# Will this change to a Trainium2 kernel pass its check?

The kernel runs 3 model parts in a row (mamba780, stable3, mt5d) on the 8 cores of one Trainium2 chip. It is written with Tile and Bass and kept as a source tree under src/, which a build step joins into one file. The check builds it, runs it in the instruction-level simulator with the race detector on, and compares the outputs with a reference. The source before the change passes.

## The change

~~~diff
--- a/src/mt5d/source.py
+++ b/src/mt5d/source.py
@@ -1,16 +1,11 @@
 from src.common.arena import BF16
 from src.mt5d import config as c
 class Source:
-    def __init__(self, g, p, tickets):
-        self.g, self.p, self.tickets, self.count, self.free, self.open = g, p, tickets, 0, {}, g.open
+    def __init__(self, g, p):
+        self.g, self.p, self.count, self.free = g, p, 0, {}
     def turn(self, engines):
         g, p = self.g, self.p
         nc, pe, act, dve = g.nc, g.pe, g.act, g.dve
-        if self.open is not g.open:
-            self.open, self.free, self.tickets = g.open, {}, ()
-        for ticket in self.tickets:
-            nc.tensor.wait_ge(*ticket)
-        self.tickets = ()
         for letter in engines:
             kt, side = self.count, self.count % 2
             ps = g.arena.bank(6 + side, BF16)[:, :c.MEM]
@@ -24,26 +19,26 @@
             self.free[side] = count.sem, count.up(copy(p.mt[:, kt, :], ps))
             self.count += 1
         g.finished(p.mem, p.mt, g.consts.ident, g.arena.pairs[3])
-def project(g, p, ready=()):
-    nc, pe, act, dve = g.nc, g.pe, g.act, g.dve
-    for ticket in ready:
-        nc.tensor.wait_ge(*ticket)
-    for half in range(2):
-        ps = g.arena.bank(6 + half)[:, :c.MEM // 2]
+    def keys(self, g, half):
+        p, nc, pe, act = self.p, g.nc, g.pe, g.act
+        ps = g.arena.bank(7)[:, :c.MEM // 2]
         cols = slice(c.MEM // 2 * half, c.MEM // 2 * (half + 1))
         for kt in range(c.KT):
             last = nc.tensor.matmul(ps, p.wck[:, kt, :], p.mt[:, kt, cols], start=kt == 0, stop=kt == c.KT - 1)
         done = pe.up(last)
         nc.scalar.wait_ge(pe.sem, done)
-        keys = act.up(nc.scalar.copy(p.ckt[:, cols], ps))
-    ps = g.arena.bank(7)[:, :c.MT * c.OWN].rearrange("p (m c) -> p m c", m=c.MT)
-    nc.tensor.wait_ge(act.sem, keys)
-    for m in range(c.MT):
-        for kt in range(c.KT):
-            last = nc.tensor.matmul(ps[:, m, :], p.mt[:, kt, 128 * m:128 * m + 128], p.wcv[:, kt, :], start=kt == 0, stop=kt == c.KT - 1)
-    done = pe.up(last)
-    nc.vector.wait_ge(pe.sem, done)
-    for i, cols in enumerate((slice(0, 64), slice(64, 96))):
-        dve.up(nc.vector.tensor_copy(p.cv[:, :, i, cols], ps[:, :, cols]))
-    g.finished(p.mt, p.wck, p.ckt, p.wcv, p.cv, g.arena.pairs[3])
+        self.kept = act.up(nc.scalar.copy(p.ckt[:, cols], ps))
+        g.finished(p.mt, p.wck, p.ckt, g.arena.pairs[3])
+    def values(self):
+        g, p = self.g, self.p
+        nc, pe, act = g.nc, g.pe, g.act
+        ps = g.arena.bank(7)[:, :c.MT * c.OWN].rearrange("p (m c) -> p m c", m=c.MT)
+        for m in range(c.MT):
+            for kt in range(c.KT):
+                last = nc.tensor.matmul(ps[:, m, :], p.mt[:, kt, 128 * m:128 * m + 128], p.wcv[:, kt, :], start=kt == 0, stop=kt == c.KT - 1)
+        done = pe.up(last)
+        nc.scalar.wait_ge(pe.sem, done)
+        for i, cols in enumerate((slice(0, 64), slice(64, 96))):
+            act.up(nc.scalar.copy(p.cv[:, :, i, cols], ps[:, :, cols]))
+        g.finished(p.mt, p.wcv, p.cv, g.arena.pairs[3])
 
--- a/src/schedule.py
+++ b/src/schedule.py
@@ -55,7 +55,7 @@
     with g.section("mamba out"):
         finish.finish(g, m)
     x.gather(m.y0[:], m.y[:], "R p c -> S p R c")
-    nc.scalar.dma_start(out=by_core(outs[0][:, :]), in_=m.y0[:])
+    nc.gpsimd.dma_start(out=by_core(outs[0][:, :]), in_=m.y0[:])
     with g.section("turn b"):
         turns.turn("ADADADADAD")
 def stable(g, m, s, t, at, x, ins, outs, turns):
@@ -70,6 +70,7 @@
         turns.turn("DADAD")
         project.project(g, s, at, range(2, 5))
         v_loads = s_load.cache(g, s.v[:5], ins["stable3_v_past"])
+        nc.sync.wait_ge(g.pe.sem, at.h_read)
         s_load.out_weights(g, s, ins, at, at.pid)
         nc.sync.wait_ge(*own)
         nc.sync.wait_ge(g.dve.sem, at.h)
@@ -82,13 +83,18 @@
         for n in range(sc.THIRDS):
             scores.scores(g, s, at, turns, n)
             softmax.softmax(g, s, at, n)
-        values.new_weights(g, s, at)
         for n in range(sc.THIRDS):
             values.values(g, s, at, v_loads, n)
+        values.new_weights(g, s, at)
         values.finish(g, s, at)
+        mem = t_load.rows(g, ins, "mem", t.mem)
+        t_load.heads(g, ins, at.pid, ("w_ck", "w_cv"), (t.wck, t.wcv))
     x.gather(s.every[:, :32 * sc.B].rearrange("p (r h b) -> p r h b", r=8, h=sc.HEADS), s.mix[:], "R p h b -> S p R h b")
+    src = source.Source(g, t)
+    with g.section("source"):
+        prepare.prepare(g, t)
+        src.turn("ADADAD")
     with g.section("head out"):
-        prepare.prepare(g, t)
         out.out(g, s, s.y_head, s.x_head, s.wo_head, 2, sc.HEAD_OUT)
         nc.sync.wait_ge(g.pe.sem, g.pe.n)
         t_load.heads(g, ins, at.pid, ("w_q", "w_k", "w_v"), (t.wq, t.wk, t.wv))
@@ -96,27 +102,23 @@
     with g.section("rest out"):
         out.out(g, s, s.y_rest, s.x_rest, s.wo_rest, 4, sc.REST_OUT)
     x.gather(t.rests[:], s.y_rest[:], "R p c -> S p R c")
-    nc.scalar.dma_start(out=by_core(outs[1][:, :768]), in_=t.x[:])
-    nc.scalar.dma_start(out=by_core(outs[1][:, 768:1536]), in_=t.rests[:, :, :sc.MID_OUT])
-    nc.scalar.dma_start(out=by_core(outs[1][:, 1536:]), in_=t.rests[:, :, sc.MID_OUT:])
-def decoder(g, t, at, x, ins, outs):
+    return src
+def decoder(g, t, at, x, ins, outs, src):
     nc = g.nc
     every1, every2 = (e[:].rearrange("p (r t) -> p r t", r=8) for e in (t.every1, t.every2))
     with g.section("own attention"):
         t_norm.norm(g, t, at, t.x, 0)
         nc.sync.wait_ge(g.pe.sem, g.pe.n)
-        mem = t_load.rows(g, ins, "mem", t.mem)
         own_attention.projections(g, t, at)
-        src = source.Source(g, t, mem)
+        src.keys(g, 0)
         own_attention.scores(g, t, at)
+        src.keys(g, 1)
         own_attention.mix(g, t, at)
-        t_load.heads(g, ins, at.pid, ("w_ck", "w_cv"), (t.wck, t.wcv))
         t_load.out_weights(g, ins, "w_o", t.wo)
         t_load.heads(g, ins, at.pid, ("w_cq",), (t.wcq,))
     x.gather(every1, t.mix[:], "R p t -> S p R t")
-    with g.section("source"):
-        src.turn("ADADAD")
-        source.project(g, t, src.free.values())
+    with g.section("source values"):
+        src.values()
     with g.section("cross attention"):
         halves = add_out.add_out(g, t, at, t.every1, t.wo, t.x, t.x1)
         t_norm.norm(g, t, at, t.x1, 1, halves)
@@ -143,6 +145,9 @@
         forward.activate(g, t, at)
         forward.parts(g, t, at)
     x.deal(t.every3[:], t.parts[:], "R p S c -> S p R c")
+    nc.sync.dma_start(out=by_core(outs[1][:, :768]), in_=t.x[:])
+    nc.sync.dma_start(out=by_core(outs[1][:, 768:1536]), in_=t.rests[:, :, :sc.MID_OUT])
+    nc.sync.dma_start(out=by_core(outs[1][:, 1536:]), in_=t.rests[:, :, sc.MID_OUT:])
     with g.section("last"):
         forward.finish(g, t)
     x.gather(t.last[:], t.y[:], "R p c -> S p R c")
@@ -150,10 +155,9 @@
 def run(g, m, s, t, x, ins, outs):
     at = SimpleNamespace(pb={})
     m.g_o = g.vectors.add(ins["mamba780_g_o"])
-    s.gain, s.bias = (g.vectors.add(ins["stable3_" + name]) for name in ("g_a", "b_a"))
     t.gains = [g.vectors.add(ins["mt5d_" + name]) for name in ("g_a", "g_c", "g_m")]
     turns = keys.Keys(g, s)
     mamba(g, m, s, at, x, ins, outs, turns)
-    stable(g, m, s, t, at, x, ins, outs, turns)
-    decoder(g, t, at, x, ins, outs)
+    src = stable(g, m, s, t, at, x, ins, outs, turns)
+    decoder(g, t, at, x, ins, outs, src)
 
--- a/src/stable3/load.py
+++ b/src/stable3/load.py
@@ -3,16 +3,16 @@
 def vectors(p, ins):
     def get(name):
         return ins["stable3_" + name]
-    loads = []
+    loads = [(p.gb, p.gb[:, i, :], get(name).rearrange("(p k) -> p k", k=c.KT)) for i, name in enumerate(("g_a", "b_a"))]
     for i, name in enumerate(("cos", "sin")):
         for s in range(2):
             loads.append((p.turn, p.turn[:, i, c.ROT * s:c.ROT * (s + 1)], get(name)[0:1, :].to_broadcast([c.B, c.ROT])))
     return loads
 def projections(g, p, ins):
     for i, tile in enumerate(p.w):
-        rows = slice(128 * c.GROUP * i, 128 * c.GROUP * (i + 1))
         for j, name in enumerate(("w_q", "w_k", "w_v")):
-            g.stream.load(tile, tile[:, :, c.OWN * j:c.OWN * (j + 1)], ins["stable3_" + name][rows, :].rearrange("(k p) c -> p k c", p=128))
+            rows = ins["stable3_" + name].rearrange("(p k) c -> p k c", k=c.KT)[:, c.GROUP * i:c.GROUP * (i + 1), :]
+            g.stream.load(tile, tile[:, :, c.OWN * j:c.OWN * (j + 1)], rows)
 def cache(g, tiles, source, start=0):
     tickets = []
     for first in range(c.IN_TILE * start, c.IN_TILE * len(tiles), c.IN_LOAD):
--- a/src/stable3/norm.py
+++ b/src/stable3/norm.py
@@ -6,6 +6,7 @@
     nc, k, act, dve, pool = g.nc, g.consts, g.act, g.dve, g.pool
     x = y0[:].rearrange("p r c -> p (r c)")
     at.sin = pool.up(nc.gpsimd.tensor_scalar(p.turn[:, 1, :c.ROT], p.turn[:, 1, :c.ROT], -1.0, None, Alu.mult))
+    at.gain = pool.up(nc.gpsimd.tensor_copy(p.gain[:], p.gb[:]))
     sums = dve.up(nc.vector.tensor_reduce(p.sums[:], x.rearrange("p (i c) -> p i c", i=3), Axis.X, Alu.add))
     nc.vector.wait_ge(dve.sem, sums)
     mean = dve.up(nc.vector.scalar_tensor_tensor(p.sums[:], p.sums[:], 1.0, p.weights[:], Alu.mult, Alu.mult, accum_out=p.mean[:]))
@@ -18,26 +19,27 @@
     log = act.up(nc.scalar.activation(p.log[:], p.var[:], Act.Ln, scale=1.0 / c.D, bias=k.eps6[:]))
     nc.scalar.wait_ge(act.sem, log)
     at.rstd = act.up(nc.scalar.activation(p.rstd[:], p.log[:], Act.Exp, scale=-0.5))
-    g.finished(y0, p.sums, p.weights, p.mean, p.h, p.sq, p.var, p.log, p.rstd, p.turn, k.eps6)
+    g.finished(y0, p.sums, p.weights, p.mean, p.h, p.sq, p.var, p.log, p.rstd, p.turn, p.gain, p.gb, k.eps6)
 def norm(g, p, at, y0):
-    nc, k, pe, act, dve = g.nc, g.consts, g.pe, g.act, g.dve
+    nc, k, pe, act, dve, pool = g.nc, g.consts, g.pe, g.act, g.dve, g.pool
     x = y0[:].rearrange("p r c -> p (r c)")
     nc.vector.wait_ge(act.sem, at.rstd)
-    for third, bank in enumerate((0, 1, 5)):
-        cols = slice(512 * third, 512 * third + 512)
-        h = at.h = dve.up(nc.vector.tensor_scalar(p.h[:, cols], x[:, cols], p.mean[:], p.rstd[:], Alu.add, Alu.mult))
-        nc.tensor.wait_ge(dve.sem, h)
+    for out, cols in ((slice(0, c.INNER), slice(0, c.INNER)), (slice(c.INNER, c.D), slice(0, c.REPEAT))):
+        at.h = dve.up(nc.vector.tensor_scalar(p.h[:, out], x[:, cols], p.mean[:], p.rstd[:], Alu.add, Alu.mult))
+    nc.tensor.wait_ge(dve.sem, at.h)
+    nc.vector.wait_ge(pool.sem, at.gain)
+    nc.scalar.wait_ge(pool.sem, at.gain)
+    for bank, tiles in ((0, range(0, 7)), (1, range(7, 13)), (5, range(13, c.KT))):
         ps = g.arena.bank(bank, BF16)
-        for i in range(4):
-            turned = nc.tensor.transpose(ps[:, 128 * i:128 * i + 128], p.h[:, 512 * third + 128 * i:512 * third + 128 * i + 128], k.ident[:])
-        done = pe.up(turned)
-        engine = nc.scalar if bank == 1 else nc.vector
-        engine.wait_ge(pe.sem, done)
-        for kt in [*range(4 * third, 4 * third + 4), *range(4 * third + 12, min(4 * third + 16, c.KT))]:
-            src, gain, bias = ps[:, 128 * (kt % 12 % 4) + 32:128 * (kt % 12 % 4) + 128], p.gain[:, kt:kt + 1], p.bias[:, kt:kt + 1]
+        for i, kt in enumerate(tiles):
+            turned = nc.tensor.transpose(ps[:, 128 * i:128 * i + 128], p.h[:, kt::c.KT], k.ident[:])
+        at.h_read = pe.up(turned)
+        (nc.scalar if bank == 1 else nc.vector).wait_ge(pe.sem, at.h_read)
+        for i, kt in enumerate(tiles):
+            src, gain, bias = ps[:, 128 * i + 32:128 * i + 128], p.gain[:, 0, kt:kt + 1], p.gain[:, 1, kt:kt + 1]
             if bank == 1:
                 at.ht_act = act.up(nc.scalar.activation(p.ht[:, kt, :], src, Act.Identity, scale=gain, bias=bias))
             else:
                 at.ht_dve = dve.up(nc.vector.tensor_scalar(p.ht[:, kt, :], src, gain, bias, Alu.mult, Alu.add))
-    g.finished(y0, p.mean, p.h, p.rstd, g.vectors.columns, p.ht, k.ident, g.arena.pairs[0], g.arena.pairs[2])
+    g.finished(y0, p.mean, p.h, p.rstd, p.gain, p.ht, k.ident, g.arena.pairs[0], g.arena.pairs[2])
 
--- a/src/stable3/plan.py
+++ b/src/stable3/plan.py
@@ -11,10 +11,10 @@
         self.w = [third.take(f"s_w{i}", [128, c.GROUP, 3 * c.OWN], BF16) for i in range(c.KT // c.GROUP)]
         take(first, "wo_head", [c.HEAD, 32, c.HEAD_OUT], BF16)
         take(first, "wo_rest", [c.HEAD, 32, c.REST_OUT], BF16)
-        take(second, "h", [128, c.INNER], BF16)
+        take(r.first.again(), "h", [128, c.D], BF16)
         take(second, "every", [c.HEAD, 32 * c.B + 32], BF16)
         for name, shape, dtype in (
-            ("turn", [c.B, 2, 2 * c.ROT], BF16),
+            ("gb", [128, 2, c.KT], BF16), ("gain", [128, 2, c.KT], F32), ("turn", [c.B, 2, 2 * c.ROT], BF16),
             ("sums", [128, 3], F32), ("weights", [128, 3], F32), ("mean", [128, 1], F32), ("sq", [128, 2], F32), ("var", [128, 1], F32),
             ("log", [128, 1], F32), ("rstd", [128, 1], F32),
             ("ht", [128, c.KT, c.B], BF16), ("qk", [c.B, 2, c.HEADS, c.HEAD], F32), ("swap", [c.B, 2, c.HEADS, 2, c.ROT], F32),
~~~

## Review

The change moves loads, output copies and the tile h between regions and queues. src/schedule.py is to show the order of sections, loads and waits before the change.

~~~text
$ cat -n src/schedule.py | sed -n '1,80p'
1	from types import SimpleNamespace
2	from concourse import mybir
3	import concourse.bass as bass
4	from src.common import consts
5	from src.common.tables import EXP_TANH, LOG_EXP, switch
6	from src.mamba780 import conv, decay, finish, gate, links, mix
7	from src.mamba780 import load as m_load
8	from src.mamba780 import norm as m_norm
9	from src.mt5d import add_out, cross_attention, forward, own_attention, prepare, source
10	from src.mt5d import load as t_load
11	from src.mt5d import norm as t_norm
12	from src.stable3 import config as sc
13	from src.stable3 import keys, masks, out, project, queries, scores, softmax, values
14	from src.stable3 import load as s_load
15	from src.stable3 import norm as s_norm
16	Engine = mybir.EngineType
17	ORDERED = {Engine.PE, Engine.Activation, Engine.DVE, Engine.Pool}
18	INT32 = mybir.dt.int32
19	def by_core(columns):
20	    return columns.rearrange("t (r c) -> t r c", r=8)
21	def mamba(g, m, s, at, x, ins, outs, turns):
22	    nc = g.nc
23	    with g.section("mamba in"):
24	        m_load.first(g, m, ins, at)
25	        at.early = g.stream.vectors("m_early", nc.scalar, m_load.early(m, ins))
26	        m_load.pair(g, m, ins, at)
27	        at.pid = nc.sync.partition_id()
28	        at.late = g.stream.vectors("m_late", nc.sync, m_load.late(m, ins, at.pid))
29	        m_load.weights(g, m, ins, at, at.pid)
30	        at.rows = g.stream.vectors("rows", nc.sync, g.vectors.loads)
31	        g.stream.vectors("s_vectors", nc.sync, s_load.vectors(s, ins))
32	        s_load.cache(g, s.k, ins["stable3_k_past"])
33	        s_load.projections(g, s, ins)
34	        switch(g, LOG_EXP)
35	        at.ready = consts.build(g)
36	        at.cleared = links.clear(g, m)
37	        masks.masks(g, s, at)
38	        m_norm.norm(g, m, at)
39	        decay.steps(g, m, at)
40	        switch(g, EXP_TANH)
41	        conv.diagonals(g, m, at)
42	        at.pair = conv.conv(g, m, at, m.w_pair, at.w_pair, (3, 2), (4, 5))
43	        decay.fade(g, m, at)
44	        links.links(g, m, at)
45	        at.val = conv.conv(g, m, at, m.w_val, at.w_val, (0, 3), (6, 7))
46	        links.weighted(g, m, at)
47	        at.vectors = g.vectors.turn(g, at.rows, 2)
48	        gate.gate(g, m, at)
49	        mix.mix(g, m, at)
50	        mix.parts(g, m, at)
51	        switch(g, LOG_EXP)
52	    x.deal(m.every[:].bitcast(INT32), m.mine[:].bitcast(INT32), "R p S c -> S p R c")
53	    with g.section("turn a"):
54	        turns.turn("ADADADADAD")
55	    with g.section("mamba out"):
56	        finish.finish(g, m)
57	    x.gather(m.y0[:], m.y[:], "R p c -> S p R c")
58	    nc.scalar.dma_start(out=by_core(outs[0][:, :]), in_=m.y0[:])
59	    with g.section("turn b"):
60	        turns.turn("ADADADADAD")
61	def stable(g, m, s, t, at, x, ins, outs, turns):
62	    nc = g.nc
63	    with g.section("attention"):
64	        own = s_load.residual(g, s, m.y0, nc.gpsimd.partition_id())
65	        s_norm.stats(g, s, at, m.y0)
66	        turns.turn("DA")
67	        s_norm.norm(g, s, at, m.y0)
68	        turns.turn("ADA")
69	        project.project(g, s, at, range(0, 2))
70	        turns.turn("DADAD")
71	        project.project(g, s, at, range(2, 5))
72	        v_loads = s_load.cache(g, s.v[:5], ins["stable3_v_past"])
73	        s_load.out_weights(g, s, ins, at, at.pid)
74	        nc.sync.wait_ge(*own)
75	        nc.sync.wait_ge(g.dve.sem, at.h)
76	        v_loads += s_load.cache(g, s.v, ins["stable3_v_past"], 5)
77	        values.clear(g, s, at)
78	        project.keep_values(g, s, at)
79	        project.turn(g, s, at)
80	        queries.queries(g, s, at)
~~~

The first part of src/schedule.py showed the mamba part and the start of stable. The tile h moves from the region named second to r.first.again(). Which tiles does src/stable3/plan.py place in which regions, and in which order?

~~~text
$ cat -n src/stable3/plan.py | sed -n '1,50p'
1	from src.common.arena import BF16, F32
2	from src.stable3 import config as c
3	class Plan:
4	    def __init__(self, r):
5	        def take(region, name, shape, dtype):
6	            tensor = region.take("s_" + name, shape, dtype)
7	            setattr(self, name, tensor)
8	        keys, values, first, second, third = (x.again() for x in (r.keys, r.values, r.first, r.second, r.third))
9	        self.k = [keys.take(f"s_k{i}", [128, c.IN_TILE, c.ROW], BF16) for i in range(c.B // c.IN_TILE)]
10	        self.v = [values.take(f"s_v{i}", [128, c.IN_TILE, c.ROW], BF16) for i in range(c.B // c.IN_TILE)]
11	        self.w = [third.take(f"s_w{i}", [128, c.GROUP, 3 * c.OWN], BF16) for i in range(c.KT // c.GROUP)]
12	        take(first, "wo_head", [c.HEAD, 32, c.HEAD_OUT], BF16)
13	        take(first, "wo_rest", [c.HEAD, 32, c.REST_OUT], BF16)
14	        take(second, "h", [128, c.INNER], BF16)
15	        take(second, "every", [c.HEAD, 32 * c.B + 32], BF16)
16	        for name, shape, dtype in (
17	            ("turn", [c.B, 2, 2 * c.ROT], BF16),
18	            ("sums", [128, 3], F32), ("weights", [128, 3], F32), ("mean", [128, 1], F32), ("sq", [128, 2], F32), ("var", [128, 1], F32),
19	            ("log", [128, 1], F32), ("rstd", [128, 1], F32),
20	            ("ht", [128, c.KT, c.B], BF16), ("qk", [c.B, 2, c.HEADS, c.HEAD], F32), ("swap", [c.B, 2, c.HEADS, 2, c.ROT], F32),
21	            ("q", [c.B, c.OWN], BF16), ("v_new", [c.B, c.OWN], BF16), ("s_new", [c.B, c.HEADS], F32),
22	            ("qt", [c.HEAD, c.HEADS, c.B], BF16), ("shift", [c.HEAD, 320], BF16),
23	            ("new", [128, c.THIRDS], F32), ("top", [128, c.THIRDS], F32), ("shift_by", [128, c.THIRDS], F32), ("total", [128, c.THIRDS], F32),
24	            ("p_new", [128, c.THIRDS], F32), ("inverse", [128, c.THIRDS], F32),
25	            ("by_seq", [c.B, 32], F32),
26	            ("third", [c.B, c.THIRDS], F32),
27	            ("by_pair", [128, 32], F32),
28	            ("by_head", [128, c.HEADS], F32),
29	            ("x_head", [c.B, c.HEAD_OUT], BF16), ("x_rest", [c.B, c.REST_OUT], BF16),
30	        ):
31	            take(r.rest, name, shape, dtype)
32	        work = r.third.again()
33	        for name, shape, dtype in (
34	            ("product", [c.B, c.HEADS, c.HEAD], F32), ("s_spread", [c.B, c.HEADS, 32], F32), ("qb", [128, 12, c.B // 2, c.HEADS], BF16),
35	            ("st", [128, c.THIRDS, c.PAST], F32), ("e", [128, c.THIRDS, c.PAST], BF16), ("p", [128, c.THIRDS, c.PAST], BF16),
36	            ("pb", [128, c.THIRDS, c.LOW, 32, c.HEADS], BF16), ("p_spread", [128, c.THIRDS, 32], F32),
37	            ("new_diag", [c.B, c.HEADS, c.B], BF16), ("mix", [c.HEAD, c.HEADS, c.B], BF16),
38	            ("y_head", [c.B, c.HEAD_OUT], BF16), ("y_rest", [c.B, c.REST_OUT], BF16),
39	        ):
40	            take(work, name, shape, dtype)
41	        self.spare = work
~~~

The lines of src/schedule.py so far do not show where regions are made. Which files of src/ define or call again(), take( or the regions, and so decide what h now shares bytes with?

~~~text
$ grep -rnE 'again\(|def take|Region|regions' src
src/stable3/plan.py:5:        def take(region, name, shape, dtype):
src/stable3/plan.py:8:        keys, values, first, second, third = (x.again() for x in (r.keys, r.values, r.first, r.second, r.third))
src/stable3/plan.py:32:        work = r.third.again()
src/mamba780/plan.py:6:        work = r.values.again()
src/mamba780/plan.py:7:        def take(region, name, shape, dtype):
src/mamba780/plan.py:10:        first, second = r.first.again(), r.second.again()
src/mamba780/plan.py:33:        inbox = r.values.again(55040)
src/common/arena.py:5:class Region:
src/common/arena.py:8:    def again(self, skip=0):
src/common/arena.py:9:        return Region(self.arena, self.start + skip, self.end)
src/common/arena.py:10:    def take(self, name, shape, dtype, owner=None):
src/common/arena.py:27:            setattr(self, name, Region(self, start, end))
src/common/consts.py:7:        def take(name, shape, dtype):
src/mt5d/plan.py:5:        def take(region, name, shape, dtype):
src/mt5d/plan.py:7:        keys, values = r.keys.again(), r.values.again()
~~~

The mt5d tiles may overlap what stable still reads, since mem, wck and wcv are now loaded inside stable. Where does src/mt5d/plan.py place mem, mt, wck, wcv, rests and their neighbours?

~~~text
$ cat -n src/mt5d/plan.py | sed -n '1,60p'
1	from src.common.arena import BF16, F32
2	from src.mt5d import config as c
3	class Plan:
4	    def __init__(self, r, spare):
5	        def take(region, name, shape, dtype):
6	            setattr(self, name, region.take("t_" + name, shape, dtype))
7	        keys, values = r.keys.again(), r.values.again()
8	        for name, shape in (
9	            ("wq", [128, c.KT, c.QK]), ("wk", [128, c.KT, c.QK]), ("wv", [128, c.KT, c.OWN]), ("wo", [c.OWN, 8, c.D]),
10	            ("mem", [128, c.MT, c.D]), ("wck", [128, c.KT, c.QK]), ("wcv", [128, c.KT, c.OWN]), ("wcq", [128, c.KT, c.QK]),
11	            ("wco", [c.OWN, 8, c.D]), ("wg", [128, c.KT, c.HID]), ("wu", [128, c.KT, c.HID]), ("wd", [128, c.HT, c.D]),
12	            ("x", [c.T, 8, c.OWN]), ("every1", [c.OWN, 8 * c.T]), ("every2", [c.OWN, 8 * c.T]),
13	            ("every3", [c.T, 8, c.OWN]), ("last", [c.T, 8, c.OWN]), ("rests", [c.T, 8, 224]),
14	        ):
15	            take(keys, name, shape, BF16)
16	        for name, shape in (
17	            ("qt", [128, 2, c.T]),
18	            ("v", [c.T, 2, c.OWN]),
19	            ("cv", [128, c.MT, 2, c.OWN]),
20	            ("hide", [c.T, 2, c.T]),
21	        ):
22	            take(spare, name, shape, BF16)
23	        for name, shape, dtype in (
24	            ("junk", [c.T, c.D], BF16), ("ssq", [c.T, 1], F32), ("log", [c.T, 1], F32), ("rstd", [c.T, 1], F32), ("rdiag", [c.T, c.T], F32),
25	            ("rb", [128, c.T], F32), ("xt", [128, c.KT, c.T], BF16), ("kt", [128, c.T], BF16),
26	            ("top", [c.T, 2], F32), ("tops", [c.T, 4], F32), ("bias", [c.T, 2], F32), ("total", [c.T, 2], F32), ("totals", [c.T, 4], F32), ("inverse", [c.T, 2], F32),
27	            ("e", [c.T, 2, c.T], BF16), ("p", [c.T, 2, c.T], BF16), ("pt", [c.T, 2 * c.T], BF16), ("mix", [c.OWN, c.T], BF16),
28	            ("mt", [128, c.KT, c.MEM], BF16), ("ckt", [128, c.MEM], BF16), ("ce", [c.T, 2, c.MEM], BF16), ("cp", [c.T, 2, c.MEM], BF16),
29	            ("cpt", [128, 2, c.MT * c.T], BF16), ("cmix", [c.OWN, c.T], BF16),
30	            ("x1", [c.T, c.D], BF16), ("x2", [c.T, c.D], BF16), ("x2_own", [c.T, c.OWN], BF16),
31	            ("gate", [128, c.HT, c.T], F32), ("act", [128, c.HT, c.T], F32), ("up", [128, c.HT, c.T], F32), ("hid", [128, c.HT, c.T], BF16),
32	            ("parts", [c.T, 8, c.OWN], BF16), ("y", [c.T, c.OWN], BF16),
33	        ):
34	            take(values, name, shape, dtype)
~~~

By the plans, h at offset 0 of r.first shares bytes with wo_head. The loads named so far go through g.stream. What does g.stream.load wait for, which engine issues it, and how do tickets and the vectors loads count?

~~~text
$ cat -n src/common/stream.py | sed -n '1,60p'
1	DEPTH = 8
2	class Stream:
3	    def __init__(self, tc):
4	        self.tc, self.nc = tc, tc.nc
5	        self.ring = [tc.alloc_semaphore(f"load{i}") for i in range(DEPTH)]
6	        self.counts, self.issued, self.done = [0] * DEPTH, 0, None
7	    def enter(self, done):
8	        self.counts, self.done = [0] * DEPTH, done
9	    def load(self, tensor, out, source):
10	        slot = self.issued % DEPTH
11	        sem = self.ring[slot]
12	        if self.counts[slot]:
13	            self.nc.sync.wait_ge(sem, self.counts[slot])
14	        self.nc.sync.dma_start(out=out, in_=source).then_inc(sem, 16)
15	        self.issued += 1
16	        self.counts[slot] += 16
17	        self.done[(sem, self.counts[slot])] = [tensor[:]]
18	        return sem, self.counts[slot]
19	    def vectors(self, name, engine, loads, *sources):
20	        sem, count = self.tc.alloc_semaphore(name), 16 * len(loads)
21	        for _, out, source in loads:
22	            engine.dma_start(out=out, in_=source).then_inc(sem, 16)
23	        self.done[(sem, count)] = [t[:] for t in {id(t): t for t in [*sources, *(t for t, _, _ in loads)]}.values()]
24	        return sem, count
~~~

The change moves work between sections and gathers, but the lines so far do not show what a section does. Where in src/ are section, finished, gather, deal and up defined?

~~~text
$ grep -rnE 'def |^class ' src/common
src/common/section.py:1:class Count:
src/common/section.py:2:    def __init__(self, tc, name):
src/common/section.py:4:    def up(self, instruction):
src/common/section.py:8:class Program:
src/common/section.py:9:    def __init__(self, tc, arena, consts, vectors, stream):
src/common/section.py:13:    def section(self, name):
src/common/section.py:15:    def finished(self, *tensors):
src/common/section.py:19:class Section:
src/common/section.py:20:    def __init__(self, program, name):
src/common/section.py:23:    def __enter__(self):
src/common/section.py:31:    def __exit__(self, *error):
src/common/arena.py:5:class Region:
src/common/arena.py:6:    def __init__(self, arena, start, end):
src/common/arena.py:8:    def again(self, skip=0):
src/common/arena.py:10:    def take(self, name, shape, dtype, owner=None):
src/common/arena.py:21:class Arena:
src/common/arena.py:22:    def __init__(self, nc, stack):
src/common/arena.py:29:    def bank(self, i, dtype=F32):
src/common/stream.py:2:class Stream:
src/common/stream.py:3:    def __init__(self, tc):
src/common/stream.py:7:    def enter(self, done):
src/common/stream.py:9:    def load(self, tensor, out, source):
src/common/stream.py:19:    def vectors(self, name, engine, loads, *sources):
src/common/tables.py:2:def switch(g, name):
src/common/consts.py:4:class Consts:
src/common/consts.py:5:    def __init__(self, region):
src/common/consts.py:7:        def take(name, shape, dtype):
src/common/consts.py:17:def build(program):
src/common/vectors.py:3:class Vectors:
src/common/vectors.py:4:    def __init__(self, region):
src/common/vectors.py:8:    def add(self, source):
src/common/vectors.py:14:    def turn(self, g, ticket, bank):
src/common/exchange.py:2:class Exchange:
src/common/exchange.py:3:    def __init__(self, collective):
src/common/exchange.py:5:    def gather(self, every, mine, pattern):
src/common/exchange.py:9:    def deal(self, every, mine, pattern):
src/common/norms.py:4:def rsqrt(nc, out, ssq, scale, eps):
~~~

In src/common/stream.py, load issues its DMA on nc.sync with a ring of eight semaphores, while vectors uses the engine it is given and a semaphore of its own; the ring's counts start afresh at enter, and done holds the tile each ticket covers. What do Section.__enter__, __exit__ and finished do in src/common/section.py, and what do they clear?

~~~text
$ cat -n src/common/section.py | sed -n '1,80p'
1	class Count:
2	    def __init__(self, tc, name):
3	        self.sem, self.n = tc.alloc_semaphore(name), 0
4	    def up(self, instruction):
5	        instruction.then_inc(self.sem, 1)
6	        self.n += 1
7	        return self.n
8	class Program:
9	    def __init__(self, tc, arena, consts, vectors, stream):
10	        self.tc, self.nc, self.arena, self.consts, self.vectors, self.stream = tc, tc.nc, arena, consts, vectors, stream
11	        self.pe, self.act, self.dve, self.pool = (Count(tc, n) for n in ("pe", "act", "dve", "pool"))
12	        self.open = None
13	    def section(self, name):
14	        return Section(self, name)
15	    def finished(self, *tensors):
16	        for count in (self.pe, self.act, self.dve, self.pool):
17	            if count.n:
18	                self.open.done.setdefault((count.sem, count.n), []).extend(t[:] for t in tensors)
19	class Section:
20	    def __init__(self, program, name):
21	        self.program, self.done = program, {}
22	        self.guard = program.tc.tile_critical(name=name, done=self.done)
23	    def __enter__(self):
24	        p = self.program
25	        for count in (p.pe, p.act, p.dve, p.pool):
26	            count.n = 0
27	        p.open = self
28	        p.stream.enter(self.done)
29	        self.guard.__enter__()
30	        return self
31	    def __exit__(self, *error):
32	        self.program.open = None
33	        return self.guard.__exit__(*error)
~~~

The keys step now runs between projections, scores and mix on bank 7 and bumps g.act and g.pe there. Which banks, counts and waits do these three use in src/mt5d/own_attention.py?

~~~text
$ cat -n src/mt5d/own_attention.py | sed -n '1,80p'
1	from concourse import mybir
2	from src.common.arena import BF16
3	from src.mt5d import config as c
4	from src.mt5d.norm import project, queries, spread
5	Act, Alu, Axis = mybir.ActivationFunctionType, mybir.AluOpType, mybir.AxisListType
6	def projections(g, p, at):
7	    nc, k, pe, act, dve = g.nc, g.consts, g.pe, g.act, g.dve
8	    q = project(g, p, at, p.wq, 3)
9	    keys = project(g, p, at, p.wk, 4)
10	    ps = g.arena.bank(5)[:c.T, :c.OWN]
11	    for kt in range(c.KT):
12	        last = nc.tensor.matmul(ps, p.xt[:, kt, :], p.wv[:, kt, :], start=kt == 0, stop=kt == c.KT - 1)
13	    v = pe.up(last)
14	    spread(g, p, at)
15	    queries(g, p, at, q, 3)
16	    nc.vector.wait_ge(pe.sem, keys)
17	    at.kt = dve.up(nc.vector.tensor_tensor(p.kt[:], g.arena.bank(4)[:, :c.T], p.rb[:], Alu.mult))
18	    nc.scalar.wait_ge(pe.sem, v)
19	    nc.scalar.wait_ge(act.sem, at.rstd)
20	    for i, cols in enumerate((slice(0, 64), slice(64, 96))):
21	        at.v = act.up(nc.scalar.activation(p.v[:, i, cols], ps[:, cols], Act.Copy, scale=p.rstd[:]))
22	    g.finished(p.wq, p.wk, p.wv, p.xt, p.qt, p.kt, p.v, p.rb, p.rstd, *g.arena.pairs[1:3])
23	def scores(g, p, at):
24	    nc, k, pe, act, dve = g.nc, g.consts, g.pe, g.act, g.dve
25	    ps = g.arena.bank(6)[:c.T, :2 * c.T].rearrange("p (i r) -> p i r", i=2)
26	    nc.tensor.matmul(ps, k.ident[:c.T, :c.T], p.hide[:], start=True, stop=False, skip_group_check=True)
27	    nc.tensor.wait_ge(dve.sem, at.kt)
28	    for i in range(2):
29	        last = nc.tensor.matmul(ps[:, i, :], p.qt[:, i, :], p.kt[:], start=False, stop=i == 1, skip_group_check=True)
30	    scored = pe.up(last)
31	    nc.vector.wait_ge(pe.sem, scored)
32	    top = dve.up(nc.vector.tensor_reduce(p.top[:], ps, Axis.X, Alu.max))
33	    nc.vector.wait_ge(dve.sem, top)
34	    bias = dve.up(nc.vector.tensor_scalar(p.bias[:], p.top[:], -c.SCALE, None, Alu.mult))
35	    nc.scalar.wait_ge(dve.sem, bias)
36	    for i in range(2):
37	        at.e = act.up(nc.scalar.activation(p.e[:, i, :], ps[:, i, :], Act.Exp, bias=p.bias[:, i:i + 1], scale=c.SCALE, accum_out=p.total[:, i:i + 1]))
38	    g.finished(p.hide, p.qt, p.kt, p.top, p.bias, p.e, p.total, k.ident, g.arena.pairs[3])
39	def mix(g, p, at):
40	    nc, k, pe, act, dve = g.nc, g.consts, g.pe, g.act, g.dve
41	    nc.vector.wait_ge(act.sem, at.e)
42	    inverse = dve.up(nc.vector.reciprocal(p.inverse[:], p.total[:]))
43	    nc.vector.wait_ge(dve.sem, inverse)
44	    pt = g.arena.bank(7, BF16)[:c.T, :2 * c.T]
45	    for i in range(2):
46	        scaled = dve.up(nc.vector.tensor_scalar(p.p[:, i, :], p.e[:, i, :], p.inverse[:, i:i + 1], None, Alu.mult))
47	        nc.tensor.wait_ge(dve.sem, scaled)
48	        last = nc.tensor.transpose(pt[:, c.T * i:c.T * i + c.T], p.p[:, i, :], k.ident[:c.T, :c.T])
49	    turned = pe.up(last)
50	    nc.vector.wait_ge(pe.sem, turned)
51	    copied = dve.up(nc.vector.tensor_copy(p.pt[:], pt))
52	    nc.tensor.wait_ge(dve.sem, copied)
53	    nc.tensor.wait_ge(act.sem, at.v)
54	    mix = g.arena.bank(3)[:c.OWN, :c.T]
55	    for i in range(2):
56	        last = nc.tensor.matmul(mix, p.v[:, i, :], p.pt[:, c.T * i:c.T * i + c.T], start=i == 0, stop=i == 1)
57	    mixed = pe.up(last)
58	    nc.vector.wait_ge(pe.sem, mixed)
59	    dve.up(nc.vector.tensor_copy(p.mix[:], mix))
60	    g.finished(p.e, p.total, p.inverse, p.p, p.pt, p.v, p.mix, k.ident, g.arena.pairs[1], g.arena.pairs[3])
~~~

In own_attention, scores makes PE wait on at.kt alone, so keys(1) may overwrite bank 7 while ACT copies keys(0). mem lies over s.k in r.keys: what do t_load.rows and heads wait for?

~~~text
$ cat -n src/mt5d/load.py | sed -n '1,40p'
1	import concourse.bass as bass
2	from src.mt5d import config as c
3	def heads(g, ins, pid, names, tiles):
4	    pair, side = pid // 2, pid % 2
5	    a, b = pair * 192 + side * 128, pair * 192 + 64
6	    tickets = []
7	    for name, tile in zip(names, tiles):
8	        rows = ins["mt5d_" + name].rearrange("(k p) c -> p k c", p=128)
9	        first, count = (b + side * 32, 32) if name.endswith("v") else (b, 64)
10	        tickets += [g.stream.load(tile, tile[:, :, :64], rows[:, :, bass.ds(a, 64)]),
11	                    g.stream.load(tile, tile[:, :, 64:], rows[:, :, bass.ds(first, count)])]
12	    return tickets
13	def out_weights(g, ins, name, tile):
14	    blocks = ins["mt5d_" + name].rearrange("(g x) c -> x g c", x=192)
15	    return [g.stream.load(tile, tile[:, 0::2, :], blocks[:96]),
16	            g.stream.load(tile, tile[:64, 1::2, :], blocks[128:]),
17	            g.stream.load(tile, tile[64:, 1::2, :], blocks[96:128])]
18	def rows(g, ins, name, tile):
19	    return [g.stream.load(tile, tile[:], ins["mt5d_" + name].rearrange("(k p) c -> p k c", p=128))]
~~~

src/mt5d/plan.py puts wq, wk, wv, wo, mem, wck and wcv first in r.keys, where s.k stands. Which sizes does src/mt5d/config.py give, so that the offsets of mem, wck and wcv in r.keys can be worked out?

~~~text
$ grep -rnE . src/mt5d/config.py
1:T = 96
2:D = 768
3:KT = D // 128
4:HALF = D // 2
5:MEM = 640
6:MT = MEM // 128
7:QK = 128
8:OWN = 96
9:HT = 2
10:HID = 128 * HT
11:EPS = 1e-6
12:SCALE = 0.125
13:HIDE = -1e30
~~~

By src/mt5d/config.py and the plan, mem covers bytes 16512 to 24192 of r.keys. The order of the readers of s.k decides the mem load. How does scores.scores order the reads of k1 and k2, and does anything there reach the sync queue before the mem load?

~~~text
$ cat -n src/stable3/scores.py | sed -n '1,30p'
1	from src.stable3 import config as c
2	def scores(g, p, at, keys, n):
3	    nc, pe, dve = g.nc, g.pe, g.dve
4	    bank = g.arena.bank(2 + n)
5	    for ready in [*at.qb, *keys.turned.values()]:
6	        nc.tensor.wait_ge(*ready)
7	    for pair in range(16 * n, 16 * n + 16):
8	        flat = p.k[pair // 8][:].rearrange("p b x -> p (b x)")
9	        done = 0
10	        for j, (first, shifts) in enumerate(c.CUTS):
11	            count, chunk, col = len(shifts), 128 * (5 * (pair % 8) + j), 32 * (pair % 16) + 4 * first
12	            last = nc.tensor.matmul(bank[:, col:col + 4 * count], flat[:, chunk:chunk + 128], p.qb[:, done:done + count, pair, :],
13	                                    start=(pair % 16, j) == (0, 0), stop=(pair % 16, j) == (15, 4), skip_group_check=True)
14	            done += count
15	    scored = pe.up(last)
16	    nc.vector.wait_ge(pe.sem, scored)
17	    for h in range(c.HEADS):
18	        quad = slice(32 * h, 32 * h + 32)
19	        at.st = dve.up(nc.vector.transpose(p.st[quad, n, :], bank[quad, :].rearrange("p (b s h) -> p h s b", s=4, h=4)[:, h]))
20	    g.finished(p.qb, p.st, *p.k[2 * n:2 * n + 2], g.arena.pairs[1 + n // 2])
~~~

src/stable3/scores.py carries no sync wait after the k reads, so the mem load is unordered against PE reads of s.k so far. In src/common/section.py, section opens tc.tile_critical with the done map. What do the docs say of it, so that it can be read whether accesses inside a section are ordered only by explicit waits?

~~~text
$ grep -rnE tile_critical docs
(library or docs, not printed)
~~~

docs/trainium-docs/programming-models/02-tile.md line 118 says that Tile puts no waits of its own between two instructions of the same section body. What does the check report on the changed kernel?

## Verdict

1. The change loads mem, w_ck and w_cv inside the attention section, splits the source work into keys and values, and moves h to r.first.
2. mem covers bytes 16512 to 24192 of r.keys (src/mt5d/plan.py lines 8 to 10: 1536 + 1536 + 1152 + 12288), over s_k1 and s_k2, tiles of 10240 bytes. PE reads them at src/stable3/scores.py lines 8 to 13. Before, mem was loaded in a later section behind line 107 of src/schedule.py. Now sync has waited for at.h_read, own, at.h and older load tickets (stream.py line 13), none of which follows the scores. This likely fires.
3. Bank 7: project used banks 6 and 7 and waited for keys at line 40 of source.py. Now both keys calls write bank 7; between them PE waits for at.kt alone (own_attention.py line 27), and self.kept is waited for nowhere in the change. mix transposes into bank 7 behind at.e, which precedes the second copy. This should fire too.
4. h against wo_head: the wait for at.h_read covers the transposes; closed.
5. The moved output copies stay open, at low weight.
6. Between two accesses of the same section body Tile puts no waits of its own, so those found unordered in 2 and 3 are likely reported as a race.

Forecast: data race.

## The check

~~~text
tile_stack_mamba780_stable3_mt5d.py: 42 modules, 1460 lines
E   concourse.bass_interp.WorkerRaceCondition: Worker process crashed during simulation: 1 (exit code 1), 2 (exit code 1), 3 (exit code 1), 4 (exit code 1), 5 (exit code 1), 6 (exit code 1), 7 (exit code 1), 8 (exit code 1)
E   Worker 1 raised bass_rust.RaceCondition: Single-core race (core 0)
E   WRITE(timed_kernel/t_mem_222) without proper synchronization with prior op READ(timed_kernel/s_k1_156) which is PE instruction #587, but this WRITE is only synchronized with PE instructions through #381. The current op is SDMA packets on HWDGE queue of SP (qSPDynamicHW) engines 0,1,2,3,4,5,6,7,8,9,10,11,12,13,14,15 (#61 on engine 0).
E   Prior Instruction I-1420 :  PE Matmult out=[dt.float32@pair1_set+408:[[1024, 128], [1, 8]]] in=[dt.bfloat16@timed_kernel/s_qb_208_set+1968:[[2304, 128], [192, 2], [1, 4]], dt.bfloat16@timed_kernel/s_k1_156_set+3072:[[5120, 128], [1, 128]]] start_tensor_calc=False stop_tensor_calc=False tile_size=(128, 128) tile_position=(0, 0)  layer=timed_kernel
E   Current Instruction I-2095 :  SP DMACopy wait:S[pe]>=42 out=[dt.bfloat16@timed_kernel/t_mem_222_set:[[3840, 128], [768, 5], [1, 768]]] in=[dt.bfloat16@mt5d_mem_set:[[768, 128], [98304, 5], [1, 768]]] queue=qSPDynamicHW mode=Copy oob_is_err=True cce_op=AluOpType.bypass single_packet=False ant_dge_precooked=True  update:S[load7]+=16 layer=timed_kernel
E   Prior READ AP: PhysicalAccessPattern(ap=[[5120, 128], [1, 128]], offset=3072, dtype=dt.bfloat16, dynamic_ap_info=None, memref='timed_kernel/s_k1_156', memsetref='timed_kernel/s_k1_156_set', shape_register=None, bass_ap=None)
E   Current WRITE AP: PhysicalAccessPattern(ap=[[3840, 128], [768, 5], [1, 768]], offset=0, dtype=dt.bfloat16, dynamic_ap_info=None, memref='timed_kernel/t_mem_222', memsetref='timed_kernel/t_mem_222_set', shape_register=None, bass_ap=None)
E   Shadow view of prior READ:508
E   Shadow view of current WRITE:1248
E   Prior Instruction Traceback:
E     File "test_sim_stack_mamba780_stable3_mt5d.py", line 1161, in test_tile_stack_mamba780_stable3_mt5d
E       _rtest()
E     File "test_sim_stack_mamba780_stable3_mt5d.py", line 867, in test_tile_stack_mamba780_stable3_mt5d
E       _ret = tile_stack_mamba780_stable3_mt5d_kernel(tc, ins, outs)
E     File "src/main.py:33, in tile_stack_mamba780_stable3_mt5d_kernel
E       schedule__run(g, m, s, t, common_exchange__Exchange(cc), ins, outs)
E     File "src/schedule.py:161, in schedule__run
E       src = schedule__stable(g, m, s, t, at, x, ins, outs, turns)
E     File "src/schedule.py:84, in schedule__stable
E       stable3_scores__scores(g, s, at, turns, n)
E     File "src/stable3/scores.py:12, in stable3_scores__scores
E       last = nc.tensor.matmul(bank[:, col:col + 4 * count], flat[:, chunk:chunk + 128], p.qb[:, done:done + count, pair, :],
E   Current Instruction Traceback:
E     File "test_sim_stack_mamba780_stable3_mt5d.py", line 1161, in test_tile_stack_mamba780_stable3_mt5d
E       _rtest()
E     File "test_sim_stack_mamba780_stable3_mt5d.py", line 867, in test_tile_stack_mamba780_stable3_mt5d
E       _ret = tile_stack_mamba780_stable3_mt5d_kernel(tc, ins, outs)
E     File "src/main.py:33, in tile_stack_mamba780_stable3_mt5d_kernel
E       schedule__run(g, m, s, t, common_exchange__Exchange(cc), ins, outs)
E     File "src/schedule.py:161, in schedule__run
E       src = schedule__stable(g, m, s, t, at, x, ins, outs, turns)
E     File "src/schedule.py:90, in schedule__stable
E       mem = mt5d_load__rows(g, ins, "mem", t.mem)
E     File "src/mt5d/load.py:19, in mt5d_load__rows
E       return [g.stream.load(tile, tile[:], ins["mt5d_" + name].rearrange("(k p) c -> p k c", p=128))]
E     File "src/common/stream.py:14, in load
E       self.nc.sync.dma_start(out=out, in_=source).then_inc(sem, 16)
E   caused by RuntimeError: in instruction I-2095: OpDebugInfo(OpDebugInfoData { op_name: None, tensorizer_id: None, filename: Some("tile_stack_mamba780_stable3_mt5d.py"), lineno: Some(136), bass_funcname: Some("common_stream__Stream.load"), kernel_name: Some("test_tile_stack_mamba780_stable3_mt5d:timed_kernel"), 
E   (The other workers' errors are in this exception's `raised`, and on stderr.)
1 failed
~~~

## Finding the cause

The output names the write of t_mem on the SP queue against the PE read of s_k1 at src/stable3/scores.py line 12, with PE ordered through #381 of #587 alone. The kept count of bank 7 also matters for a cure. Where in the changed src/ is kept named?

~~~text
$ grep -rnE 'kept|nc\.sync\.wait_ge|at\.h_read' src
src/stable3/norm.py:36:        at.h_read = pe.up(turned)
src/stable3/norm.py:37:        (nc.scalar if bank == 1 else nc.vector).wait_ge(pe.sem, at.h_read)
src/schedule.py:73:        nc.sync.wait_ge(g.pe.sem, at.h_read)
src/schedule.py:75:        nc.sync.wait_ge(*own)
src/schedule.py:76:        nc.sync.wait_ge(g.dve.sem, at.h)
src/schedule.py:99:        nc.sync.wait_ge(g.pe.sem, g.pe.n)
src/schedule.py:111:        nc.sync.wait_ge(g.pe.sem, g.pe.n)
src/schedule.py:125:        nc.sync.wait_ge(g.pe.sem, g.pe.n)
src/schedule.py:139:            nc.sync.wait_ge(*half)
src/common/stream.py:13:            self.nc.sync.wait_ge(sem, self.counts[slot])
src/mt5d/source.py:30:        self.kept = act.up(nc.scalar.copy(p.ckt[:, cols], ps))
~~~

The mem load is to come behind the last reads of s.k on PE. Which lines of the changed src/schedule.py stand between the scores loop and the mem load, and what else follows on nc.sync?

~~~text
$ cat -n src/schedule.py | sed -n '61,125p'
61	def stable(g, m, s, t, at, x, ins, outs, turns):
62	    nc = g.nc
63	    with g.section("attention"):
64	        own = s_load.residual(g, s, m.y0, nc.gpsimd.partition_id())
65	        s_norm.stats(g, s, at, m.y0)
66	        turns.turn("DA")
67	        s_norm.norm(g, s, at, m.y0)
68	        turns.turn("ADA")
69	        project.project(g, s, at, range(0, 2))
70	        turns.turn("DADAD")
71	        project.project(g, s, at, range(2, 5))
72	        v_loads = s_load.cache(g, s.v[:5], ins["stable3_v_past"])
73	        nc.sync.wait_ge(g.pe.sem, at.h_read)
74	        s_load.out_weights(g, s, ins, at, at.pid)
75	        nc.sync.wait_ge(*own)
76	        nc.sync.wait_ge(g.dve.sem, at.h)
77	        v_loads += s_load.cache(g, s.v, ins["stable3_v_past"], 5)
78	        values.clear(g, s, at)
79	        project.keep_values(g, s, at)
80	        project.turn(g, s, at)
81	        queries.queries(g, s, at)
82	        softmax.new_scores(g, s, at)
83	        for n in range(sc.THIRDS):
84	            scores.scores(g, s, at, turns, n)
85	            softmax.softmax(g, s, at, n)
86	        for n in range(sc.THIRDS):
87	            values.values(g, s, at, v_loads, n)
88	        values.new_weights(g, s, at)
89	        values.finish(g, s, at)
90	        mem = t_load.rows(g, ins, "mem", t.mem)
91	        t_load.heads(g, ins, at.pid, ("w_ck", "w_cv"), (t.wck, t.wcv))
92	    x.gather(s.every[:, :32 * sc.B].rearrange("p (r h b) -> p r h b", r=8, h=sc.HEADS), s.mix[:], "R p h b -> S p R h b")
93	    src = source.Source(g, t)
94	    with g.section("source"):
95	        prepare.prepare(g, t)
96	        src.turn("ADADAD")
97	    with g.section("head out"):
98	        out.out(g, s, s.y_head, s.x_head, s.wo_head, 2, sc.HEAD_OUT)
99	        nc.sync.wait_ge(g.pe.sem, g.pe.n)
100	        t_load.heads(g, ins, at.pid, ("w_q", "w_k", "w_v"), (t.wq, t.wk, t.wv))
101	    x.gather(t.x[:], s.y_head[:], "R p c -> S p R c")
102	    with g.section("rest out"):
103	        out.out(g, s, s.y_rest, s.x_rest, s.wo_rest, 4, sc.REST_OUT)
104	    x.gather(t.rests[:], s.y_rest[:], "R p c -> S p R c")
105	    return src
106	def decoder(g, t, at, x, ins, outs, src):
107	    nc = g.nc
108	    every1, every2 = (e[:].rearrange("p (r t) -> p r t", r=8) for e in (t.every1, t.every2))
109	    with g.section("own attention"):
110	        t_norm.norm(g, t, at, t.x, 0)
111	        nc.sync.wait_ge(g.pe.sem, g.pe.n)
112	        own_attention.projections(g, t, at)
113	        src.keys(g, 0)
114	        own_attention.scores(g, t, at)
115	        src.keys(g, 1)
116	        own_attention.mix(g, t, at)
117	        t_load.out_weights(g, ins, "w_o", t.wo)
118	        t_load.heads(g, ins, at.pid, ("w_cq",), (t.wcq,))
119	    x.gather(every1, t.mix[:], "R p t -> S p R t")
120	    with g.section("source values"):
121	        src.values()
122	    with g.section("cross attention"):
123	        halves = add_out.add_out(g, t, at, t.every1, t.wo, t.x, t.x1)
124	        t_norm.norm(g, t, at, t.x1, 1, halves)
125	        nc.sync.wait_ge(g.pe.sem, g.pe.n)
~~~

s.k is also touched by the turns, whose copies go on other engines than PE. Does src/stable3/keys.py write p.k from ACT or DVE, and do its counts reach PE before the scores, so that one PE wait covers them?

~~~text
$ cat -n src/stable3/keys.py | sed -n '1,35p'
1	from src.common.arena import BF16
2	from src.stable3 import config as c
3	class Keys:
4	    def __init__(self, g, p):
5	        self.g, self.p, self.count, self.free, self.turned, self.open = g, p, 0, [None, None], {}, None
6	    def turn(self, engines):
7	        g = self.g
8	        nc, pe, act, dve = g.nc, g.pe, g.act, g.dve
9	        if self.open is not g.open:
10	            self.open, self.free, self.turned = g.open, [None, None], {}
11	        start = self.count // c.TURNS
12	        for letter in engines:
13	            tile, at = self.p.k[self.count // c.TURNS], self.count % c.TURNS
14	            flat = tile[:].rearrange("p b x -> p (b x)")[:, 1024 * at:1024 * at + 1024]
15	            side = self.count % 2
16	            ps = g.arena.bank(6 + side, BF16)
17	            if self.free[side]:
18	                nc.tensor.wait_ge(*self.free[side])
19	            for i in range(8):
20	                last = nc.tensor.transpose(ps[:, 128 * i:128 * i + 128], flat[:, 128 * i:128 * i + 128], g.consts.ident[:])
21	            done = pe.up(last)
22	            count, engine, copy = (act, nc.scalar, nc.scalar.copy) if letter == "A" else (dve, nc.vector, nc.vector.tensor_copy)
23	            engine.wait_ge(pe.sem, done)
24	            self.free[side] = self.turned[letter] = count.sem, count.up(copy(flat, ps))
25	            self.count += 1
26	        g.finished(g.consts.ident, g.arena.pairs[3], *self.p.k[start:-(-self.count // c.TURNS)])
~~~

The prepare step now runs in the section source, ahead of the section of out.out. Which tiles and waits does src/stable3/out.py use?

~~~text
$ cat -n src/stable3/out.py | sed -n '1,30p'
1	from concourse import mybir
2	from src.stable3 import config as c
3	Alu = mybir.AluOpType
4	def out(g, p, y, x, weights, bank, cols):
5	    nc, pe, dve = g.nc, g.pe, g.dve
6	    ps = g.arena.bank(bank)[:, :cols]
7	    for i in range(32):
8	        last = nc.tensor.matmul(ps, p.every[:, c.B * i:c.B * i + 128], weights[:, i, :], start=i == 0, stop=i == 31)
9	    done = pe.up(last)
10	    nc.vector.wait_ge(pe.sem, done)
11	    dve.up(nc.vector.tensor_tensor(y[:], ps[:c.B], x[:], Alu.add))
12	    g.finished(p.every, weights, y, x, g.arena.pairs[bank // 2])
~~~

softmax stands between the scores on PE and the values. Which PE instructions and which waits does src/stable3/softmax.py bring in, so that the PE count after the loop is known to be reached without a wait on sync?

~~~text
$ cat -n src/stable3/softmax.py | sed -n '1,40p'
1	from concourse import mybir
2	from src.stable3 import config as c
3	Act, Alu, Axis = mybir.ActivationFunctionType, mybir.AluOpType, mybir.AxisListType
4	def new_scores(g, p, at):
5	    nc, pe, act, dve = g.nc, g.pe, g.act, g.dve
6	    ps = g.arena.bank(0)[:, :c.THIRDS]
7	    nc.tensor.wait_ge(dve.sem, at.s_spread)
8	    nc.tensor.wait_ge(*at.qb[0])
9	    done = pe.up(nc.tensor.matmul(ps, p.s_spread[:].rearrange("p h i -> p (h i)"), p.third[:], start=True, stop=True))
10	    nc.scalar.wait_ge(pe.sem, done)
11	    at.new = act.up(nc.scalar.copy(p.new[:], ps))
12	    g.finished(p.s_spread, p.third, p.new, g.arena.pairs[0])
13	def softmax(g, p, at, n):
14	    nc, act, dve, pool = g.nc, g.act, g.dve, g.pool
15	    one = slice(n, n + 1)
16	    nc.vector.wait_ge(dve.sem, at.st)
17	    top = dve.up(nc.vector.tensor_reduce(p.top[:, one], p.st[:, n, :], Axis.X, Alu.max))
18	    nc.vector.wait_ge(dve.sem, top)
19	    nc.vector.wait_ge(act.sem, at.new)
20	    bias = dve.up(nc.vector.tensor_scalar(p.shift_by[:, one], p.top[:, one], p.new[:, one], -c.SCALE, Alu.max, Alu.mult))
21	    nc.scalar.wait_ge(dve.sem, bias)
22	    act.up(nc.scalar.activation(p.e[:, n, :], p.st[:, n, :], Act.Exp, bias=p.shift_by[:, one], scale=c.SCALE, accum_out=p.total[:, one]))
23	    powers = act.up(nc.scalar.activation(p.p_new[:, one], p.new[:, one], Act.Exp, bias=p.shift_by[:, one], scale=c.SCALE))
24	    nc.vector.wait_ge(act.sem, powers)
25	    total = dve.up(nc.vector.tensor_tensor(p.total[:, one], p.total[:, one], p.p_new[:, one], Alu.add))
26	    nc.vector.wait_ge(dve.sem, total)
27	    inverse = dve.up(nc.vector.reciprocal(p.inverse[:, one], p.total[:, one]))
28	    nc.vector.wait_ge(dve.sem, inverse)
29	    scaled = dve.up(nc.vector.tensor_scalar(p.p[:, n, :], p.e[:, n, :], p.inverse[:, one], None, Alu.mult))
30	    at.p_new = dve.up(nc.vector.tensor_tensor(p.p_new[:, one], p.p_new[:, one], p.inverse[:, one], Alu.mult))
31	    nc.vector.wait_ge(dve.sem, scaled)
32	    nc.vector.wait_ge(pool.sem, at.pb_zero)
33	    for h in range(c.HEADS):
34	        quad = slice(32 * h, 32 * h + 32)
35	        at.pb[n] = dve.up(nc.vector.transpose(p.pb[quad, n, :, :, h], p.p[quad, n, :].rearrange("p (s x) -> p s x", s=4)))
36	    g.finished(p.top, p.st, p.shift_by, p.e, p.total, p.p_new, p.inverse, p.p, p.pb, p.new)
~~~

Sync waits for no PE count after at.h_read before the mem load, scores waits for the turn copies on PE, and kept is named only where it is set, at source.py line 30. Does the kernel pass once sync waits for the scores and PE waits for both copies from bank 7?

The message names the WRITE of t_mem by the SP queue against the READ of s_k1 by PE #587 at src/stable3/scores.py line 12, while the write follows PE through #381 alone. The change put the load at line 90 of src/schedule.py into the attention section. There sync last waits for PE at line 73, for at.h_read, before the scores; the waits at lines 75 and 76 and those of stream.py line 13 follow no score. mem, wck and wcv lie over s_k1 and s_k2. A second missing order of the same change, not named by the message, is cured too: both keys calls use bank 7, mix transposes into it, and the count kept, set at source.py line 30, is waited for nowhere in src/.

~~~diff
--- a/src/schedule.py
+++ b/src/schedule.py
@@ -83,6 +83,7 @@
         for n in range(sc.THIRDS):
             scores.scores(g, s, at, turns, n)
             softmax.softmax(g, s, at, n)
+        nc.sync.wait_ge(g.pe.sem, g.pe.n)
         for n in range(sc.THIRDS):
             values.values(g, s, at, v_loads, n)
         values.new_weights(g, s, at)
@@ -112,7 +113,9 @@
         own_attention.projections(g, t, at)
         src.keys(g, 0)
         own_attention.scores(g, t, at)
+        nc.tensor.wait_ge(g.act.sem, src.kept)
         src.keys(g, 1)
+        nc.tensor.wait_ge(g.act.sem, src.kept)
         own_attention.mix(g, t, at)
         t_load.out_weights(g, ins, "w_o", t.wo)
         t_load.heads(g, ins, at.pid, ("w_cq",), (t.wcq,))
~~~

The kernel likely passes. The sync wait puts the mem, w_ck and w_cv loads behind the last scores on PE, and the two PE waits put the second keys product and the transposes of mix behind the ACT copies from bank 7. Each awaited count is reached without anything that stands behind the wait.

~~~text
tile_stack_mamba780_stable3_mt5d.py: 42 modules, 1463 lines
Relative error of output 0 in the simulator: 3.768e-03
Relative error of output 1 in the simulator: 4.821e-03
Relative error of output 2 in the simulator: 7.801e-03
1 passed
~~~

The fix was run again with one part left out at a time (lines of the changed kernel):
- src/schedule.py:86: needed; without it: E   concourse.bass_interp.WorkerRaceCondition: Worker process crashed during simulation: 1 (exit code 1), 2 (exit code 1), 3 (exit code 1), 4 (exit code 1), 5 (exit code 1), 6 (exit code 1), 7 (exit c
- src/schedule.py:115: needed; without it: E   concourse.bass_interp.WorkerRaceCondition: Worker process crashed during simulation: 1 (exit code 1), 2 (exit code 1), 3 (exit code 1), 4 (exit code 1), 5 (exit code 1), 6 (exit code 1), 7 (exit c
- src/schedule.py:116: needed; without it: E   concourse.bass_interp.WorkerRaceCondition: Worker process crashed during simulation: 1 (exit code 1), 2 (exit code 1), 4 (exit code 1), 5 (exit code 1), 6 (exit code 1), 7 (exit code 1), 8 (exit c

## Why

The change moved the mem load into the attention section. t_mem shares bytes with s_k1, and no sync wait before the load followed the scores: at.h_read (src/schedule.py line 73) is an earlier PE count. The check named the SP write of t_mem against the PE read of s_k1 at src/stable3/scores.py line 12. By the source, PE could also rewrite bank 7, in keys(1) and mix, before ACT had copied the keys. With a sync wait for the PE count after the scores loop and PE waits for src.kept around keys(1), the check passed; leaving out any one brought WorkerRaceCondition back, in messages that break off before naming a tile. The mem load failed in the scores' section without a sync wait for their PE count; it held there with one, and before the change in a later section.

Read before the verdict: src/schedule.py:1-80, src/stable3/plan.py:1-50, src/mt5d/plan.py:1-60, src/common/stream.py:1-60, src/common/section.py:1-80, src/mt5d/own_attention.py:1-80, src/mt5d/load.py:1-40, src/stable3/scores.py:1-30.
